# Will this change to a Trainium2 kernel pass its check?

The kernel runs 3 model parts in a row (bitnet, griffin, tinyllama) on the 8 cores of one Trainium2 chip. It is written with Tile and Bass and kept as a source tree under src/, which a build step joins into one file. The check builds it, runs it in the instruction-level simulator with the race detector on, and compares the outputs with a reference. The source before the change passes.

## The change

~~~diff
--- a/src/bitnet/loads.py
+++ b/src/bitnet/loads.py
@@ -10,9 +10,9 @@
         parts.append((m.cs[:, i, 0:2, :], f.ins[name][0:256, :].rearrange("(t p) e -> p t e", p=128)))
         parts.append((m.cs[0:64, i, 2, :], f.ins[name][256:320, :]))
     return [(m.cs, parts)]
-def own_columns(f, m):
-    x, sp = f.ins["bitnet_x"], f.nc.sync
-    pid, pair, half = f.ids.pid(sp), f.ids.pair(sp), f.ids.half(sp)
+def own_columns(f, m, engine):
+    x = f.ins["bitnet_x"]
+    pid, pair, half = f.ids.pid(engine), f.ids.pair(engine), f.ids.half(engine)
     own = x[:, bass.ds(pid * 256, 256)]
     parts = [(m.xo[:, 0:2, :], own[0:256, :].rearrange("(t p) c -> p t c", p=128)), (m.xo[0:64, 2, :], own[256:320, :])]
     cols = bass.ds(pair * 128 + 2048, 128)
--- a/src/common/lines.py
+++ b/src/common/lines.py
@@ -13,7 +13,7 @@
         self.done.setdefault((line.sem, value), []).extend(t[:] for t in tensors)
 @contextmanager
 def section(f, name):
-    lines = f.engines + f.stream.ring + [f.stream.gate, f.stream.soft]
+    lines = f.engines + f.stream.ring + [f.stream.gate]
     for line in lines:
         line.at = 0
     s = Section()
--- a/src/common/stream.py
+++ b/src/common/stream.py
@@ -16,21 +16,25 @@
         self.f = f
         self.ring = [Line(f.tc, f"load{i}") for i in range(RING)]
         self.gate = Line(f.tc, "gate")
-        self.soft = Line(f.tc, "soft")
+        self.softs = 0
         self.turn = 0
         self.fine = False
     def issue(self, s, loads, after=None, engine=None, share=WIDE):
         engine = engine or self.f.nc.sync
         if after and loads:
             engine.wait_ge(after[0].sem, after[1])
+        if engine is self.f.nc.gpsimd:
+            line = Line(self.f.tc, f"soft{self.softs}")
+            self.softs += 1
+            for out, src in (piece for _, parts in loads for part in parts for piece in self.pieces(*part, share)):
+                line.up(engine.dma_start(out=out, in_=src), 16)
+            s.finish(line, line.at, *[tensor for tensor, _ in loads])
+            return
         for tensor, parts in loads:
-            if engine is self.f.nc.gpsimd:
-                line = self.soft
-            else:
-                line = self.ring[self.turn % RING]
-                self.turn += 1
-                if line.at:
-                    engine.wait_ge(line.sem, line.at)
+            line = self.ring[self.turn % RING]
+            self.turn += 1
+            if line.at:
+                engine.wait_ge(line.sem, line.at)
             for out, src in (piece for part in parts for piece in self.pieces(*part, share)):
                 line.up(engine.dma_start(out=out, in_=src), 16)
             s.finish(line, line.at, tensor)
--- a/src/common/vectors.py
+++ b/src/common/vectors.py
@@ -16,10 +16,10 @@
     COLS[_name] = len(ROWS)
     ROWS += [_name] * _count
 USED, FIRST = len(ROWS), 20
-def sources(f, name):
+def sources(f, name, engine):
     v = f.ins[name]
     if name == "bitnet_g_m":
-        pid, pair = f.ids.pid(f.nc.sync), f.ids.pair(f.nc.sync)
+        pid, pair = f.ids.pid(engine), f.ids.pair(engine)
         return [(0, 2, v[bass.ds(pid * 256, 256)].rearrange("(k p) -> k p", p=128)), (2, 1, v[bass.ds(pair * 128 + 2048, 128)].rearrange("(k p) -> k p", p=128))]
     if name == "griffin_taps":
         return [(0, 8, v[:, :].rearrange("j (k p) -> (j k) p", p=128))]
@@ -29,10 +29,10 @@
 def first_load(f):
     v = f.vectors
     return (v.first_rows, [(v.first_rows[:FIRST, :], f.ins["bitnet_g_a"][:].rearrange("(k p) -> k p", p=128))])
-def rest_loads(f, count):
+def rest_loads(f, count, engine):
     v, parts = f.vectors, []
     for name, first in COLS.items():
-        for at, n, src in sources(f, name):
+        for at, n, src in sources(f, name, engine):
             row = v.rows[first + at : first + at + n, :]
             parts.append((row.rearrange("p (a b) -> p a b", b=32) if src.shape[-1] == 32 else row, src))
     return [(v.rows, parts[i::count]) for i in range(count)]
--- a/src/schedule.py
+++ b/src/schedule.py
@@ -7,7 +7,7 @@
 from src.common import consts, tables, vectors, warm
 from src.common.exchange import Piece, Share, gather, row
 from src.common.frame import ORDERED
-from src.common.stream import HALF, THIN
+from src.common.stream import HALF, THIN, WIDE
 from src.griffin import branches, gates, prepare
 from src.griffin import down as griffin_down
 from src.griffin import gate_up as griffin_gate_up
@@ -48,16 +48,19 @@
     tiny_prepare.mask(f, e)
     lift.clear(f, m)
     down.clear_repeats(f, w)
-    f.ids.read(f.nc.gpsimd)
+    pool = f.nc.gpsimd
+    f.ids.read(pool)
+    small = vectors.rest_loads(f, 2, pool)
+    f.stream.load("vectors0", small[:1], engine=pool)
     f.ids.read(f.nc.vector)
     f.stream.load("bitnet_heads", bitnet_loads.heads(f, w))
     vectors.turn(f, True)
     lift.run(f, m, w)
+    f.stream.load("vectors1", bitnet_loads.own_columns(f, m, pool) + small[1:], engine=pool)
     f.stream.fine = True
     heads = [Piece(m.mixG0, m.mix0[:]), Piece(m.mixG1, m.mix1[:]), shared_head(m)]
     with gather(f, spreads=[m.mixG0, m.mixG1, m.mixG2, b.zG0, b.zG1, b.zG2, (b.stats, b.stats)], hops=4, spares=[m.spare[:]], local=[m.kvG]) as wire:
-        large, small = bitnet_loads.out_weights(f, w), bitnet_loads.own_columns(f, m) + vectors.rest_loads(f, 2)
-        attend.first(f, m, w, [small[0], large[0], *small[1:3], large[1], small[3]])
+        attend.first(f, m, w, bitnet_loads.out_weights(f, w))
         f.stream.load("bitnet_gate", hidden, share=HALF)
         f.stream.load("bitnet_lower", lower, share=THIN)
         spare = (f.consts.zero[:16, :8], m.spare)
@@ -96,7 +99,7 @@
         halves(wire, [g.xG1], [g.z1], "s0 h0 s1", rows[1])
         branches.run(f, g, gw)
         halves(wire, (g.uG0, g.uG1), (g.u0, g.u1), "s0 h0 s1 h1")
-    f.stream.load("keys_values", tiny_loads.keys_values(f, tw), engine=f.nc.gpsimd)
+    f.stream.load("keys_values", tiny_loads.keys_values(f, tw), engine=pool)
     warm.wait(f, "u", 2, bank=2)
 def shared_head(m):
     half = lambda x, r: x[..., TOKENS_HALF * (r % 2) : TOKENS_HALF * (r % 2 + 1)]
@@ -126,12 +129,13 @@
         griffin_mix_out.squares(f, g, 1)
         halves(wire, (g.zG0, g.zG1), (g.zz0, g.zz1), "s0 h0 s1 s2 h1", (g.statsz, g.row))
     keys, values = tiny_loads.past(f, e)
-    f.stream.load("caches", [keys] + tiny_loads.queries(f, tw) + [values], share=THIN)
+    f.stream.load("keys_queries", [keys] + tiny_loads.queries(f, tw), share=THIN)
     warm.wait(f, "z1", 2)
     back, rows = f.place("bitnet_back", hand_back.PLAN), hand_back.landing(f)
     own, last = f.place("griffin_back", griffin_back.PLAN), griffin_back.landing(f)
     with gather(f, spreads=[t.xG, (e.stats, e.stats)], shares=[g.sum1, g.sum0, b.sum2], home=[rows[:], last[128:, :]], hops=5) as wire:
         shares(wire, (b.sum2, down.sources(b, 2)))
+        f.stream.load("values", [values], engine=f.nc.gpsimd, share=4 * WIDE)
         griffin_gate_up.run(f, g, w)
         griffin_down.parts(f, g, w, 1)
         shares(wire, (g.sum1, griffin_down.sources(g, 1)))
~~~

## Review

The diff gives each gpsimd load section in stream.issue a fresh Line named soft plus a counter, and drops the single soft line from section resets. In the file of that hunk, how does the class around issue place, name and finish the loads?

~~~text
$ cat -n src/common/stream.py | sed -n '1,80p'
1	from concourse import bass
2	from src.common.lines import Line, section
3	RING = 8
4	WIDE = 16384
5	HALF = 8192
6	THIN = 4096
7	def near_far(f, t, src, view, cols=slice(None), out=slice(None), engine=None):
8	    half, parts = src.shape[0] // 2, []
9	    for other in (False, True):
10	        rows = src[bass.ds(f.ids.die(engine or f.nc.sync, other) * half, half), cols]
11	        n = t.shape[1] // 2
12	        parts.append((t[:, n * other : n * (other + 1), out], view(rows)))
13	    return (t, parts)
14	class Stream:
15	    def __init__(self, f):
16	        self.f = f
17	        self.ring = [Line(f.tc, f"load{i}") for i in range(RING)]
18	        self.gate = Line(f.tc, "gate")
19	        self.soft = Line(f.tc, "soft")
20	        self.turn = 0
21	        self.fine = False
22	    def issue(self, s, loads, after=None, engine=None, share=WIDE):
23	        engine = engine or self.f.nc.sync
24	        if after and loads:
25	            engine.wait_ge(after[0].sem, after[1])
26	        for tensor, parts in loads:
27	            if engine is self.f.nc.gpsimd:
28	                line = self.soft
29	            else:
30	                line = self.ring[self.turn % RING]
31	                self.turn += 1
32	                if line.at:
33	                    engine.wait_ge(line.sem, line.at)
34	            for out, src in (piece for part in parts for piece in self.pieces(*part, share)):
35	                line.up(engine.dma_start(out=out, in_=src), 16)
36	            s.finish(line, line.at, tensor)
37	    def pieces(self, out, src, share):
38	        if not self.fine or len(out.shape) != 3 or out.shape[0] < 64:
39	            return [(out, src)]
40	        rows, row = out.shape[1], out.shape[0] // 16 * out.shape[2] * 2
41	        count = min(rows, max(1, round(rows * row / share)))
42	        cuts = max(1, row // share) if count == rows else 1
43	        spans, width = [slice(rows * k // count, rows * (k + 1) // count) for k in range(count)], out.shape[2] // cuts
44	        return [(out[:, span, width * c : width * (c + 1)], src[:, span, width * c : width * (c + 1)]) for span in spans for c in range(cuts)]
45	    def load(self, name, loads, engine=None, behind=(), share=WIDE):
46	        with section(self.f, name) as s:
47	            if behind:
48	                sp = self.f.nc.sync
49	                s.finish(self.gate, self.gate.up(sp.keepalive_nop([sp.lower_ap(t[:]) for t in behind])), *behind)
50	            self.issue(s, loads, engine=engine, share=share)
~~~

stream.py lines 14-50 show that load wraps issue in section, that ring lines are waited on before reuse at line 33, and that the soft line has no such wait. The diff also changes the section list in lines.py: how do Line, finish and section create semaphores and clear the counts?

~~~text
$ cat -n src/common/lines.py | sed -n '1,60p'
1	from contextlib import contextmanager
2	class Line:
3	    def __init__(self, tc, name):
4	        self.sem, self.at = tc.alloc_semaphore(name), 0
5	    def up(self, inst, by=1):
6	        inst.then_inc(self.sem, by)
7	        self.at += by
8	        return self.at
9	class Section:
10	    def __init__(self):
11	        self.done = {}
12	    def finish(self, line, value, *tensors):
13	        self.done.setdefault((line.sem, value), []).extend(t[:] for t in tensors)
14	@contextmanager
15	def section(f, name):
16	    lines = f.engines + f.stream.ring + [f.stream.gate, f.stream.soft]
17	    for line in lines:
18	        line.at = 0
19	    s = Section()
20	    with f.tc.tile_critical(name=name, done=s.done):
21	        yield s
22	        for line in lines:
23	            if line.at:
24	                s.done.setdefault((line.sem, line.at), [])
~~~

lines.py lines 15-24 show that section zeroes the at counts and enters tile_critical, before any fresh line of the changed issue is allocated. How do the libraries define tile_critical and alloc_semaphore, and is there a reset at critical exit?

~~~text
$ grep -rnE 'tile_critical|def alloc_semaphore|critical_sem|def free_semaphore|sem_clear' lib/concourse
(library or docs, not printed)
~~~

The grep pointed to tile_rust.pyi, alloc_semaphore at line 734 and tile_critical at line 849, which answers where both are declared, but gives no reset rule. Lines 850 to 927 lie just behind the second declaration: what does done require?

~~~text
$ cat -n lib/concourse/tile_rust.pyi | sed -n '850,927p'
(library or docs, not printed)
~~~

The same grep pointed to alloc_semaphore at line 734 and free_semaphores at line 751 of tile_rust.pyi. What do the lines around them say of a semaphore that is allocated, and of when it is cleared?

~~~text
$ cat -n lib/concourse/tile_rust.pyi | sed -n '728,765p'
(library or docs, not printed)
~~~

The docstring from line 735 of tile_rust.pyi says that alloc_semaphore takes a semaphore from the Bass pool, which is given back and cleared at the close of the context, or sooner if free_semaphores is called in a critical section, and line 849 declares tile_critical without body rules. The clearing of a line between sections stays open. What do the pages in docs say of done and of values?

~~~text
$ grep -rnE 'tile_critical|done=|alloc_semaphore' docs
(library or docs, not printed)
~~~

The docs grep pointed to 02-tile.md lines 118 to 173 for critical sections and said at line 147 that values count from entry. How must the values in done cover DMA, and may a section use a line from an earlier one?

~~~text
$ cat -n docs/trainium-docs/programming-models/02-tile.md | sed -n '134,178p'
(library or docs, not printed)
~~~

02-tile.md lines 147 to 175 answer that listed values count from entry, that an increment of a listed semaphore, unless it comes from another core, waits for the former section's count, that whole tiles are to be listed, and that the semaphore of a GpSimd DMA should get no other increments, should not be listed in a For_i, If, Switch or block, and should total 65,535 at most over all sections. The diff moves values, own_columns and vector rows to the Pool engine. Where in src/ are those sources, issue calls, Pool ids and destination tiles named?

~~~text
$ grep -rnE 'def past|caches|soft|\.issue\(|\.first\(|def first|rest_loads|own_columns|ids\.|def (die|pid|pair|half|read)\b|values\b|vectors\.rows|v\.rows|m\.xo|gpsimd' src
src/griffin/gates.py:31:    soft = g.soft[:].unsqueeze(2).broadcast_to([128, 2, 128])
src/griffin/gates.py:32:    n = f.dve.up(nc.vector.scalar_tensor_tensor(out=keep[:], in0=keep[:], scalar=1.0, in1=soft, op0=OP.add, op1=OP.mult))
src/griffin/gates.py:57:    s.finish(f.dve, at, u, m, keep, rest, gates, feeds, g.trail0, trail, side, g.soft)
src/griffin/down.py:40:def first(f, g):
src/griffin/feed.py:11:def pair(bank, at=0):
src/griffin/plan.py:4:    "soft": ("fix", 5248, [128, 2], F32),
src/griffin/prepare.py:20:        at = f.dve.up(nc.vector.tensor_scalar(out=g.soft[:], in0=rate, scalar1=0.0, scalar2=None, op0=OP.max))
src/griffin/prepare.py:23:        at = f.dve.up(nc.vector.tensor_tensor(out=g.soft[:], in0=g.soft[:], in1=g.tmp[:], op=OP.add))
src/griffin/prepare.py:25:        f.dve.up(nc.vector.tensor_scalar(out=g.soft[:], in0=g.soft[:], scalar1=-4.0, scalar2=None, op0=OP.mult))
src/griffin/prepare.py:35:        s.finish(f.dve, f.dve.at, g.soft, g.half_r, g.half_i, g.bsum, g.tmp, f.vectors.cols)
src/griffin/hand_back.py:20:    with f.tc.If(f.ids.pid(sp) < 1):
src/schedule.py:44:    f.ids.read(f.nc.sync)
src/schedule.py:51:    f.ids.read(f.nc.gpsimd)
src/schedule.py:52:    f.ids.read(f.nc.vector)
src/schedule.py:59:        large, small = bitnet_loads.out_weights(f, w), bitnet_loads.own_columns(f, m) + vectors.rest_loads(f, 2)
src/schedule.py:60:        attend.first(f, m, w, [small[0], large[0], *small[1:3], large[1], small[3]])
src/schedule.py:69:        f.ids.read(f.nc.tensor)
src/schedule.py:99:    f.stream.load("keys_values", tiny_loads.keys_values(f, tw), engine=f.nc.gpsimd)
src/schedule.py:119:        f.ids.read(f.nc.scalar)
src/schedule.py:128:    keys, values = tiny_loads.past(f, e)
src/schedule.py:129:    f.stream.load("caches", [keys] + tiny_loads.queries(f, tw) + [values], share=THIN)
src/schedule.py:161:        tiny_attend.values(f, t)
src/schedule.py:163:        griffin_down.first(f, g)
src/schedule.py:170:    with f.tc.If(f.ids.pid(f.nc.sync) < 1):
src/common/ids.py:4:    def read(self, *engines):
src/common/ids.py:7:    def pid(self, engine):
src/common/ids.py:12:    def half(self, engine):
src/common/ids.py:14:    def pair(self, engine):
src/common/ids.py:16:    def die(self, engine, other=False):
src/common/lines.py:16:    lines = f.engines + f.stream.ring + [f.stream.gate, f.stream.soft]
src/common/stream.py:10:        rows = src[bass.ds(f.ids.die(engine or f.nc.sync, other) * half, half), cols]
src/common/stream.py:19:        self.soft = Line(f.tc, "soft")
src/common/stream.py:27:            if engine is self.f.nc.gpsimd:
src/common/stream.py:28:                line = self.soft
src/common/stream.py:50:            self.issue(s, loads, engine=engine, share=share)
src/common/consts.py:20:        f.pool.up(nc.gpsimd.memset(c.ones[:], 1.0))
src/common/consts.py:21:        f.pool.up(nc.gpsimd.memset(c.causal[:], 0.0))
src/common/consts.py:22:        n = f.pool.up(nc.gpsimd.memset(c.ones32[:], 1.0))
src/common/consts.py:23:        nc.gpsimd.wait_ge(f.pool.sem, n)
src/common/consts.py:24:        f.pool.up(nc.gpsimd.affine_select(out=c.ident[:], in_=c.ones[:], pattern=[[-1, 128]], compare_op=OP.is_equal, fill=0.0, base=0, channel_multiplier=1))
(104 lines in all)
~~~

The grep gave call sites (past at schedule.py line 128, first at line 60, ids.pid in hand_back.py line 20) but was cut at 40 of 104 lines, so the Pool destinations and past itself were not shown. Schedule lines around 128 are the diff's hunk: what surrounds past and values in the order of the exchange, and where is values read?

~~~text
$ cat -n src/schedule.py | sed -n '88,166p'
88	        f.stream.load("griffin_weights", late, behind=[b.sum1], share=THIN)
89	        down.total(f, b, g, 0)
90	        down.squares(f, b, g, 0)
91	        halves(wire, [g.xG0], [g.z0], "s0 s1 h0", rows[0])
92	        down.total(f, b, g, 1)
93	        down.keep_rest(f, b)
94	        branches.near(f, g, gw)
95	        down.squares(f, b, g, 1)
96	        halves(wire, [g.xG1], [g.z1], "s0 h0 s1", rows[1])
97	        branches.run(f, g, gw)
98	        halves(wire, (g.uG0, g.uG1), (g.u0, g.u1), "s0 h0 s1 h1")
99	    f.stream.load("keys_values", tiny_loads.keys_values(f, tw), engine=f.nc.gpsimd)
100	    warm.wait(f, "u", 2, bank=2)
101	def shared_head(m):
102	    half = lambda x, r: x[..., TOKENS_HALF * (r % 2) : TOKENS_HALF * (r % 2 + 1)]
103	    return Piece(m.mixG2, m.mix2[:], place=lambda t, r, far: half(t[:, r % 4 // 2], r), part=half)
104	def exchange(wire, landings, sources, squares, small=False, **more):
105	    pieces = [Piece(landing, source[:], small=small) for landing, source in zip(landings, sources)]
106	    order = [(1, i) for i in range(len(pieces) + 1)] + [(2, i) for i in range(len(pieces)) if not small]
107	    wire.hops(pieces + [row(*squares)], order, **more)
108	def halves(wire, landings, sources, order, *rows):
109	    pieces = [Piece(landing, source[:]) for landing, source in zip(landings, sources)] + [row(*one) for one in rows]
110	    wire.hops(pieces, [("sh".index(step[0]) + 1, int(step[1])) for step in order.split()])
111	def shares(wire, *sums):
112	    order = [(die, i) for i in range(len(sums)) for die in (0, 1)]
113	    wire.hops([Share(*one) for one in sums], order)
114	def griffin(f, b, bw, g, w, e, t, tw):
115	    with gather(f, spreads=[g.mG0, g.mG1, g.zG0, g.zG1, (g.statsz, g.statsz)], hops=2) as wire:
116	        gates.run(f, g, w)
117	        f.stream.load("griffin_down", griffin_loads.down(f, w), share=THIN)
118	        halves(wire, (g.mG0, g.mG1), (g.m0, g.m1), "s0 h0 s1 h1")
119	        f.ids.read(f.nc.scalar)
120	        down.rest_parts(f, b, bw, range(4), (5, 6, 1, 2))
121	        griffin_mix_out.run(f, g, w, b.y, 0)
122	        down.rest_parts(f, b, bw, range(4, 7), (7, 4, 5))
123	        griffin_mix_out.squares(f, g, 0)
124	        griffin_mix_out.run(f, g, w, b.y, 1)
125	        down.rest_parts(f, b, bw, range(7, 8), (6,))
126	        griffin_mix_out.squares(f, g, 1)
127	        halves(wire, (g.zG0, g.zG1), (g.zz0, g.zz1), "s0 h0 s1 s2 h1", (g.statsz, g.row))
128	    keys, values = tiny_loads.past(f, e)
129	    f.stream.load("caches", [keys] + tiny_loads.queries(f, tw) + [values], share=THIN)
130	    warm.wait(f, "z1", 2)
131	    back, rows = f.place("bitnet_back", hand_back.PLAN), hand_back.landing(f)
132	    own, last = f.place("griffin_back", griffin_back.PLAN), griffin_back.landing(f)
133	    with gather(f, spreads=[t.xG, (e.stats, e.stats)], shares=[g.sum1, g.sum0, b.sum2], home=[rows[:], last[128:, :]], hops=5) as wire:
134	        shares(wire, (b.sum2, down.sources(b, 2)))
135	        griffin_gate_up.run(f, g, w)
136	        griffin_down.parts(f, g, w, 1)
137	        shares(wire, (g.sum1, griffin_down.sources(g, 1)))
138	        griffin_gate_up.last(f, g, w)
139	        tiny_prepare.rotation(f, t)
140	        griffin_down.parts(f, g, w, 0)
141	        shares(wire, (g.sum0, griffin_down.sources(g, 0)))
142	        down.rest_sums(f, b)
143	        griffin_down.second(f, g, e)
144	        exchange(wire, (t.xG,), (e.z,), squares=(e.stats, e.row), small=True, settle=True)
145	        hand_back.turn(f, b, back)
146	        griffin_back.turn(f, g, own, 1)
147	        home = [(lambda r: hand_back.own_place(rows, r), back.own[:]), (lambda r: hand_back.shared_place(rows, r), back.shared[:])]
148	        home += [(lambda r: griffin_back.place(last, 1, r), own.own1[:])]
149	        wire.hops((), (), home=home, filled=[rows[:], last[128:, :]])
150	    residual.turn(f, g, e)
151	    tiny_prepare.turn_keys(f, e, range(12), (7, 0, 1, 7, 0, 1, 6, 5, 7, 6, 5, 7))
152	    return own, rows, last
153	def tinyllama(f, e, t, w, g, own, rows, last):
154	    t = t.__class__({**vars(t), **vars(e)})
155	    f.stream.load("behind_x3", tiny_loads.out(f, w), behind=t.xG)
156	    with gather(f, spreads=[t.mixG], home=[t.yG[:LAST], last[:128, :]], hops=3) as wire:
157	        qkv.run(f, t, w)
158	        hand_back.store(f, rows)
159	        griffin_back.store(f, last, 1)
160	        tiny_attend.weights(f, t)
161	        tiny_attend.values(f, t)
162	        wire.hops([Piece(t.mixG, t.mix[:], small=True)], [(1, 0)])
163	        griffin_down.first(f, g)
164	        griffin_back.turn(f, g, own, 0)
165	        wire.hops((), (), home=[(lambda r: griffin_back.place(last, 0, r), own.own0[:])], filled=[last[:128, :]])
166	        griffin_back.store(f, last, 0)
~~~

The former grep left the bodies of past, keys_values and own_columns unseen. Which engine's registers do these source builders name, and where do vector rows, xo and the values tile lie?

~~~text
$ grep -rnE 'def past|ids\.(die|half|pair)|near_far\(|e\.(keys|values|past|cache)|"(xo|cs|rows|first_rows|values|keys|cache[a-z_]*|past[a-z_]*|vk|pv|pk)"|\.issue\(|\.rows\b|m\.xo|parallel|return \[keys|e\.v|e\.k' src
src/griffin/loads.py:3:    return near_far(f, t, f.ins[name], lambda rows: rows.rearrange("(r j p) c -> j p r c", j=count, p=128)[j])
src/schedule.py:129:    f.stream.load("caches", [keys] + tiny_loads.queries(f, tw) + [values], share=THIN)
src/common/stream.py:7:def near_far(f, t, src, view, cols=slice(None), out=slice(None), engine=None):
src/common/stream.py:10:        rows = src[bass.ds(f.ids.die(engine or f.nc.sync, other) * half, half), cols]
src/common/stream.py:50:            self.issue(s, loads, engine=engine, share=share)
src/common/vectors.py:5:    "rows": ("fix", 2432, [128, 128]),
src/common/vectors.py:7:    "first_rows": ("fix", 2848, [32, 128]),
src/common/vectors.py:22:        pid, pair = f.ids.pid(f.nc.sync), f.ids.pair(f.nc.sync)
src/common/vectors.py:36:            row = v.rows[first + at : first + at + n, :]
src/common/vectors.py:38:    return [(v.rows, parts[i::count]) for i in range(count)]
src/common/vectors.py:41:    rows, cols, n = (v.first_rows, v.first_cols, FIRST) if first else (v.rows, v.cols, USED)
src/tinyllama/loads.py:3:def past(f, t):
src/tinyllama/loads.py:8:        parts += near_far(f, w.wkv, f.ins[name], chunks, out=slice(64 * i, 64 * i + 64), engine=f.nc.gpsimd)[1]
src/tinyllama/loads.py:13:        rows = src[bass.ds(f.ids.die(f.nc.sync, bool(other)) * 1024, 1024), :]
src/tinyllama/loads.py:19:    return [near_far(f, w.wo, f.ins["tinyllama_w_o"], chunks)]
src/tinyllama/qkv.py:25:        q = f.banks[0][:, : 4 * TOKENS].rearrange("p (j t) -> p j t", j=4)[:, :, bass.ds(f.ids.half(nc.vector) * OWN, OWN)]
src/tinyllama/qkv.py:30:    return ap[:, bass.ds(f.ids.half(engine) * OWN, OWN)]
src/bitnet/mix_out.py:12:    return whole if j < 2 else whole[:, bass.ds(f.ids.half(f.nc.tensor) * HALF, HALF)]
src/bitnet/mix_out.py:46:        places = (0, 0, bass.ds(f.ids.half(nc.tensor) * HALF, HALF))
src/bitnet/plan.py:9:    "cs": ("work", 5120, [128, 2, 3, 64]),
src/bitnet/plan.py:14:    "xo": ("work", 9536, [128, 3, 256]),
src/bitnet/lift.py:70:                nc.tensor.transpose(view[:, 320 * j + t0 : 320 * j + t0 + n], m.xo[:n, t, 128 * j : 128 * (j + 1)], f.consts.ident[:n, :n])
src/bitnet/lift.py:75:        s.finish(f.pe, f.pe.at, m.xo, m.xs, f.consts.ident)
src/bitnet/loads.py:15:    pid, pair, half = f.ids.pid(sp), f.ids.pair(sp), f.ids.half(sp)
src/bitnet/loads.py:17:    parts = [(m.xo[:, 0:2, :], own[0:256, :].rearrange("(t p) c -> p t c", p=128)), (m.xo[0:64, 2, :], own[256:320, :])]
src/bitnet/loads.py:20:    return [(m.xo, parts), (m.xs, both)]
src/bitnet/loads.py:22:    die, core = f.ids.die(f.nc.sync), f.ids.pid(f.nc.sync) % 4
src/bitnet/loads.py:34:    pid, pair = f.ids.pid(f.nc.sync), f.ids.pair(f.nc.sync)
src/bitnet/loads.py:38:                          for part in near_far(f, t, src, view, cols, out)[1]]))
src/bitnet/loads.py:45:        part = lambda t, src, cols, out: near_far(f, t, src[rows, :], view, cols, out)[1]
src/bitnet/attend.py:83:        f.stream.issue(s, rides, share=HALF)
~~~

schedule.py lines 128-151 showed the exchange around values but no read of its tile; the grep showed xo (9536), rows (2432), first_rows (2848) and rides issued at attend.py line 83, but neither the body of past nor its register. What lies beside those places, which lines build past, and who awaits rides?

~~~text
$ grep -rnE '^(F32|BF16).*PLAN|rides|def (first|past|turn|own_columns|out_weights)\b|tinyllama_(past|cache|k|v)|(past|cache)_?[kv]|_cache|"work", (8[5-9]|9[0-9]|10[0-9])[0-9]{2},|"fix", 2[3-9][0-9]{2},|rebase|dma_reset|sem_clear|gpsimd.*(wait_ge|dma|send|remote)|e\.(vals|past_v|pv|old_v|vs)|return \(.*\), \(|settle|barrier' src
src/main.py:6:def tile_stack_bitnet_griffin_tinyllama_kernel(tc, ins, outs):
src/griffin/down.py:40:def first(f, g):
src/griffin/hand_back.py:9:def turn(f, g, t, h, bank=2):
src/schedule.py:144:        exchange(wire, (t.xG,), (e.z,), squares=(e.stats, e.row), small=True, settle=True)
src/common/arena.py:34:        return self.nc.alloc_sbuf_tensor_at(name, list(shape), dtype, offset=self.base + STARTS[zone] + at)
src/common/lines.py:13:        self.done.setdefault((line.sem, value), []).extend(t[:] for t in tensors)
src/common/lines.py:24:                s.done.setdefault((line.sem, line.at), [])
src/common/tables.py:7:    f.nc.scalar.preload_act_table_set(name)
src/common/consts.py:11:    "eps": ("fix", 2304, [128, 1], F32),
src/common/consts.py:12:    "one": ("fix", 2336, [128, 1], F32),
src/common/consts.py:20:        f.pool.up(nc.gpsimd.memset(c.ones[:], 1.0))
src/common/consts.py:21:        f.pool.up(nc.gpsimd.memset(c.causal[:], 0.0))
src/common/consts.py:22:        n = f.pool.up(nc.gpsimd.memset(c.ones32[:], 1.0))
src/common/consts.py:23:        nc.gpsimd.wait_ge(f.pool.sem, n)
src/common/consts.py:26:        f.dve.up(nc.vector.memset(c.zero[:], 0.0))
src/common/consts.py:27:        f.dve.up(nc.vector.memset(c.eps[:], EPS))
src/common/consts.py:28:        n = f.dve.up(nc.vector.memset(c.one[:], 1.0))
src/common/vectors.py:5:    "rows": ("fix", 2432, [128, 128]),
src/common/vectors.py:6:    "cols": ("fix", 2688, [128, 40], F32),
src/common/vectors.py:7:    "first_rows": ("fix", 2848, [32, 128]),
src/common/vectors.py:39:def turn(f, first):
src/common/exchange.py:16:    def hops(self, pieces, order, home=(), filled=(), settle=False):
src/common/exchange.py:45:                    cc.wait_inc(own[1], 4 * bits(NEAR if p.small else ALL), acquire=[p.near[:], *spares], block_collective=settle)
src/common/exchange.py:48:                    cc.wait_inc(own[2], 4 * bits(FAR) if p.small else 3 * bits(ALL), acquire=[p.far[:], *spares], block_collective=settle)
src/tinyllama/config.py:11:    "tinyllama_k_past": ("hbm", QUADS, None, None),
src/tinyllama/config.py:12:    "tinyllama_v_past": ("hbm", QUADS, None, None),
src/tinyllama/prepare.py:10:        n = f.pool.up(nc.gpsimd.memset(t.mask[:], 0.0))
src/tinyllama/prepare.py:13:            nc.gpsimd.wait_ge(f.pool.sem, n)
src/tinyllama/prepare.py:15:            nc.gpsimd.wait_ge(f.pool.sem, n)
src/tinyllama/prepare.py:23:        f.dve.up(nc.vector.memset(t.q[:], 0.0))
src/tinyllama/prepare.py:31:    with section(f, f"tinyllama_keys{pairs[0]}") as s:
src/tinyllama/loads.py:3:def past(f, t):
src/tinyllama/attend.py:35:def turn(f, t, s, soft):
src/tinyllama/attend.py:56:    with section(f, "tinyllama_values") as s:
src/tinyllama/residual.py:5:def turn(f, g, t):
src/build.py:25:    out, todo = set(), list(nodes)
src/build.py:48:        self.names, self.modules, self.drop, self.edits, self.strong, self.futures = {}, {}, [], [], set(), []
src/build.py:89:            self.edits.append((n.lineno, n.col_offset, n.end_col_offset, new))
src/build.py:95:                self.edit(n.lineno, n.col_offset, n.id, new)
src/build.py:103:                        self.edits.append((a.lineno, a.col_offset, a.end_col_offset, f"{a.name} as {self.prefix}{short}"))
(65 lines in all)
~~~

The grep put rows at byte 2432, cols at 2688 and first_rows at 2848, and past has no die, half, pair or near_far line in loads.py. It did not show past's body, rides or neighbours of xo, all left open. Line 16 of exchange.py is hops: what do the Pool sends, waits and sections there require of the new Pool load?

~~~text
$ cat -n src/common/exchange.py | sed -n '8,87p'
8	    return bin(mask).count("1")
9	def there(arm, rank, ap, sem):
10	    own = arm.logical % 8
11	    pa = PhysicalAddress.from_phys(logical_to_physical_core_id(arm.logical - own + rank, arm.node_id_4), node_id=arm.node_id_4)
12	    return bass.Dst(ap, rid=pa.rid, pnc=pa.pnc, write_sem=sem.sem)
13	class Wire:
14	    def __init__(self, f, cc):
15	        self.f, self.cc, self.sems = f, cc, iter(cc.sems)
16	    def hops(self, pieces, order, home=(), filled=(), settle=False):
17	        cc = self.cc
18	        sems = [[next(self.sems) if take else None for take in p.sems] for p in pieces]
19	        homed, read = next(self.sems) if home else None, next(self.sems)
20	        for arm in self.f.tc.SwitchCoreId(POOL, n=128):
21	            rank = arm.logical % 8
22	            mates, others, sent = [rank ^ 1, rank ^ 2, rank ^ 3], [rank ^ 4, rank ^ 5, rank ^ 6, rank ^ 7], []
23	            def send(source, *ends):
24	                cc.remote_dma_fused([bass.RemoteDMATransfer(dma_engine_mask=mask, srcs=[bass.Src(*own or [source])], dsts=dsts) for mask, dsts, *own in ends], local_sem=read)
25	                sent.append(([own[0] for _, _, *own in ends if own] or [source], sum(bits(mask) for mask, *_ in ends)))
26	            for hop, i in [step for step in order if not isinstance(pieces[step[1]], Share)]:
27	                p, (crossed, beside, beyond) = pieces[i], sems[i]
28	                if hop == 1:
29	                    source, slot, far = p.of(rank), p.slot(rank, 0), p.slot(rank, 1)
30	                    around = [bass.Dst(slot, write_sem=beside.sem)] + [there(arm, mate, slot, beside) for mate in mates]
31	                    if p.local:
32	                        send(source, (ALL, around))
33	                    elif p.small:
34	                        send(source, (FAR, [there(arm, other, far, beyond) for other in others]), (NEAR, around))
35	                    else:
36	                        send(source, (FAR, [there(arm, rank ^ 4, far, crossed)]))
37	                        send(source, (ALL, around))
38	                else:
39	                    slot = p.slot(rank ^ 4, 1)
40	                    cc.wait_inc(crossed, bits(FAR), acquire=[slot], block_collective=True)
41	                    send(slot, (ALL, [there(arm, mate, slot, beyond) for mate in mates]))
42	            for p, own in zip(pieces, sems):
43	                if not isinstance(p, Share):
44	                    spares = [p.slot(r, 0) for r in range(8) if r not in p.senders]
45	                    cc.wait_inc(own[1], 4 * bits(NEAR if p.small else ALL), acquire=[p.near[:], *spares], block_collective=settle)
46	                    if p.local:
47	                        continue
48	                    cc.wait_inc(own[2], 4 * bits(FAR) if p.small else 3 * bits(ALL), acquire=[p.far[:], *spares], block_collective=settle)
49	            for die, i in [step for step in order if isinstance(pieces[step[1]], Share)]:
50	                p, (arrived,), slot = pieces[i], sems[i], pieces[i].landing[:, rank]
51	                for flip in range(4):
52	                    r = 4 * die + (rank % 4 ^ flip)
53	                    to = bass.Dst(slot, write_sem=arrived.sem) if r == rank else there(arm, r, slot, arrived)
54	                    send(None, (ALL if r // 4 == rank // 4 else FAR, [to], p.part(r)))
55	            for place, source in home:
56	                to = bass.Dst(place(rank), write_sem=homed.sem) if rank == 0 else there(arm, 0, place(rank), homed)
57	                send(source, (ALL if rank < 4 else FAR, [to]))
58	            for p, own in zip(pieces, sems):
59	                if isinstance(p, Share):
60	                    cc.wait_inc(own[0], 4 * (bits(ALL) + bits(FAR)), acquire=[p.landing[:]])
61	            if rank == 0 and home:
62	                cc.wait_inc(homed, len(home) * (4 * bits(ALL) + 4 * bits(FAR)), acquire=filled)
63	            cc.wait_inc(read, sum(n for _, n in sent), acquire_for_writing=[source for sources, _ in sent for source in sources])
64	class Share:
65	    sems = (1,)
66	    def __init__(self, landing, sources):
67	        self.landing, self.parts = landing, [t[:, k] for t in sources for k in range(t.shape[1])]
68	    def part(self, r):
69	        return self.parts[r]
70	class Piece:
71	    def __init__(self, landing, source, place=lambda t, r, far: t[:, r % 4], part=lambda source, r: source, senders=range(8), spare=None, small=False, local=False):
72	        (self.near, self.far), self.source, self.place, self.part = landing, source, place, part
73	        self.senders, self.spare, self.small, self.local = senders, spare, small, local
74	        self.sems = (0, 1, 0) if local else (1, 1, 1)
75	    def of(self, r):
76	        return self.part(self.source, r) if r in self.senders else self.spare[0]
77	    def slot(self, r, far):
78	        return self.place(self.far if far else self.near, r, far) if r in self.senders else self.spare[1][:, r]
79	def row(landing, source):
80	    return Piece((landing, landing), source[:1, :], place=lambda t, r, far: t[4 * far + r % 4 : 4 * far + r % 4 + 1], small=True)
81	@contextmanager
82	def gather(f, spreads=(), home=(), hops=1, spares=(), shares=(), local=()):
83	    f.gathers += 1
84	    outs = [t[:] for near, far in spreads for t in ([near] if near is far else [near, far])] + [*home, *spares, *[t[:] for t in (*shares, *local)]]
85	    with f.tc.collective(replica_groups=GROUP, shared_outs=outs, sems=3 * len(spreads) + len(shares) + len(local) + hops * (1 + bool(home)), stream=f.gathers % 2) as cc:
86	        yield Wire(f, cc)
~~~

exchange.py lines 20-63 showed hops running in Pool arms with remote sends and wait_inc, and no wait there on a load line; a requirement on the new Pool load was not shown. The bodies of past and attend.first, the neighbours of xo and the values tile stay open. Does the changed kernel pass the check?

## Verdict

1. The change gives each Pool load section a new semaphore, moves own_columns and vector rows to Pool before the first gather, and moves values to Pool after the b.sum2 shares.
2. Semaphore race: the old soft line served whatever load was issued on gpsimd, and section set its count back to 0 (lines.py 16-18). A new line starts at 0, lists its tensors at its total, and has no other user in the changed issue. This meets 02-tile.md items 1 and 8, so it is closed.
3. Ring: stream.py line 33 still guards reuse within a section, and line 157 of 02-tile.md holds this core's increments of a listed line back until the count of the section before is complete. Closed.
4. Data race: done lists the tensors. By line 153 of 02-tile.md a DMA of the body is held until what came earlier on any tensor it touches is finished. By line 154, two tensors that alloc_sbuf_tensor_at put on shared bytes under different names are ordered at the edges of the section like overlapping accesses to one tensor, unless the kernel built the handle itself.
5. Early overwrite: rows lies at 2432 with 128 columns, cols at 2688 and first_rows at 2848 (vectors.py 5-7). If the default type has 2 bytes, rows ends at 2688. That type and the neighbours of xo (9536) were not read: open, likely harmless.
6. Registers: the diff passes pool to the id lookups and reads pool first. No near_far or die line appeared in past, whose body was not read.
7. Deadlock weighs most: values sits on Pool between hops (exchange.py 20-63). It can wait for earlier readers of its bytes, which were not read. Open, as are semaphore supply, rebase and attend.first's use of two rides; weighed as likely fine.

Forecast: passes.

## The check

~~~text
tile_stack_bitnet_griffin_tinyllama.py: 45 modules, 1939 lines
Relative error of output 0 in the simulator: 6.164e-03
Relative error of output 1 in the simulator: 7.808e-03
Relative error of output 2 in the simulator: 7.855e-03
1 passed
~~~

## What the pass rests on

The check passed with relative errors of 6.164e-03, 7.808e-03 and 7.855e-03, though a pass gives no reason. The change lists all tensors of a Pool section at the total of one line. Does the kernel fail if each tensor is listed at its running count instead?

In the changed issue of src/common/stream.py a Pool section puts its DMAs on one new semaphore, and s.finish lists every tensor at the final count. That guards readers of m.xo, m.xs and the vector rows, since increments of unordered DMAs can arrive mixed. Listing each tensor at its running count lets a reader of m.xo wait for a count that increments of the later m.xs or row DMAs can also meet. The kernel should fail with a semaphore race on that soft line in the vectors1 section.

~~~diff
--- a/src/common/stream.py
+++ b/src/common/stream.py
@@ -26,9 +26,10 @@
         if engine is self.f.nc.gpsimd:
             line = Line(self.f.tc, f"soft{self.softs}")
             self.softs += 1
-            for out, src in (piece for _, parts in loads for part in parts for piece in self.pieces(*part, share)):
-                line.up(engine.dma_start(out=out, in_=src), 16)
-            s.finish(line, line.at, *[tensor for tensor, _ in loads])
+            for tensor, parts in loads:
+                for out, src in (piece for part in parts for piece in self.pieces(*part, share)):
+                    line.up(engine.dma_start(out=out, in_=src), 16)
+                s.finish(line, line.at, tensor)
             return
         for tensor, parts in loads:
             line = self.ring[self.turn % RING]
~~~

The build likely succeeds and the race detector should stop the run with a SemaphoreRace on a soft line, at a wait for m.xo or m.xs that increments of later Pool DMAs can meet.

~~~text
tile_stack_bitnet_griffin_tinyllama.py: 45 modules, 1940 lines
E   concourse.bass_interp.WorkerRaceCondition: Worker process crashed during simulation: 1 (exit code 1), 2 (exit code 1), 3 (exit code 1), 4 (exit code 1), 5 (exit code 1), 6 (exit code 1), 7 (exit code 1), 8 (exit code 1)
E   Worker 1 raised bass_rust.SemaphoreRace: PE (I-3976) waits for semaphore $115 soft1 >= 32, which can be met by Pool (I-600) (incremented it to 16), Pool (I-601) (incremented it to 32) and also by Pool (I-609) (incremented it to 160), Pool (I-610) (incremented it to 176): on hardware the wait may pass after either.
E   (The other workers' errors are in this exception's `raised`, and on stderr.)
1 failed
~~~

## Why

In the changed src/common/stream.py, `issue` gives each Pool load a new soft semaphore and lists every tensor of that load at its final count, which needs the increments of all its DMAs. The try listed each tensor at its running count instead and failed with a SemaphoreRace on soft1: the PE wait for 32 could be met by the Pool increments to 16 and 32, but also by those to 160 and 176. This isolates the listed count. The runs do not isolate the moved loads, the place of values on Pool or the separate semaphores. In these runs, a listed count short of the total failed where later DMAs of the section raised the same semaphore with no wait between, while totals held.

Read before the verdict: src/common/stream.py:1-80, src/common/lines.py:1-60, lib/concourse/tile_rust.pyi:850-927, lib/concourse/tile_rust.pyi:728-765, docs/trainium-docs/programming-models/02-tile.md:134-178, src/schedule.py:88-166, src/common/exchange.py:8-87.
